# Will this change to a Trainium2 kernel pass its check?

The kernel runs 3 model parts in a row (starcoder3, gmlpb, pe) on the 8 cores of one Trainium2 chip. It is written with Tile and Bass and kept as a source tree under src/, which a build step joins into one file. The check builds it, runs it in the instruction-level simulator with the race detector on, and compares the outputs with a reference. The source before the change passes.

## The change

~~~diff
--- a/src/gmlp/order.py
+++ b/src/gmlp/order.py
@@ -8,25 +8,22 @@
     for b in (0, 1):
         enter.norm_in(s, b, x, ready)
         fill(s, 11 - 2 * b)
-        if b == 0:
-            eplan.load(s, ("w_k", "w_q", "w_v", "w_o", "w_up"), [s.m["wu_over"]])
-        else:
+        if b:
             down.own(s, 0, range(4, 5), s.down_ring, s.act)
         enter.turn(s, b, ring)
         enter.seed(s, b, big)
         fill(s, 2)
         enter.project(s, b, big)
         if b == 0:
-            plan.load_win(s, 1, 1, (0, 1), [s.m["sv"], (s.pe, s.pe.n)])
+            win0_over = (s.pe, s.pe.n)
         else:
-            eplan.load(s, ("w_down",), [s.m["sv"]])
             down.send_rows(s, 0, [s.m["sv"]])
         fill(s, 20)
         gate.mix(s, b, big)
         if b == 0:
-            plan.load_win(s, 1, 1, (2, 3), [s.m["gate"]])
-            plan.load_win(s, 1, 0, range(4), ())
+            eplan.load(s, ("w_k", "w_q", "w_v"), [s.m["gate"], win0_over])
             eplan.load_bias(s)
+            plan.load_wout(s, 1, 1, [s.m["wu_over"]])
             down.settle(s)
             down.send(s, 0, 4, 1, after=s.m["gate"])
         gate.seed(s, b, big, x, ready)
@@ -43,7 +40,10 @@
             down.send(s, 1)
         x = out
     gate.send(s, ready)
-    s.sp.wait(s.m["all1", 0])
+    eplan.load(s, ("w_o",), [s.m["all1", 0]])
+    for j in (4, 5):
+        down.load(s, j)
+    eplan.load(s, ("w_up", "w_down"), ())
     eplan.load_scale(s, s.els, "ls_a", None)
     eplan.load_scale(s, s.elm, "ls_m", None)
     s.m["block1_over"] = [(s.pe, s.pe.n), (s.dve, s.dve.n), (s.act, s.act.n)]
--- a/src/gmlp/plan.py
+++ b/src/gmlp/plan.py
@@ -2,8 +2,8 @@
 from src.common.plan import region
 from src.gmlp.config import N
 def place(s):
-    s.win = [region(s, "E").take(f"win{b}", [128, 2, 4, 1536]) for b in (0, 1)]
-    places = [[("C", 6144), ("C", 12288)], [("E", 24576), ("F", 15360)]]
+    s.win = [region(s, x).take(f"win{b}", [128, 2, 4, 1536]) for b, x in enumerate("EF")]
+    places = [[("C", 6144), ("C", 12288)], [("E", 24576), ("A", 15360)]]
     s.wout = [[region(s, *x).take(f"wout{b}_{h}", [128, 6, 512]) for h, x in enumerate(p)] for b, p in enumerate(places)]
     d = region(s, "D")
     s.wpos_raw = d.take("wpos_raw", [128, 4, 512])
@@ -23,8 +23,8 @@
     assert d.at_ <= d.first + 24 * 1024
     s.bin_rows, s.bout_rows = [s.rows_a, s.rows_c], [s.rows_a[96:97, :512], s.rows_a[96:97, 512:]]
 def load_first(s, after):
-    load_win(s, 0, 1, range(4), ())
-    load_win(s, 0, 0, range(4), after)
+    load_win(s, 0, 1)
+    load_win(s, 0, 0, after)
     load_wout(s, 1, 0)
 def load_wout(s, b, h, after=()):
     mark = s.stream.load(s.wout[b][h], rows(s.ins[N + f"w_out{b}"])[:, 6 * h : 6 * h + 6], after)
@@ -41,11 +41,9 @@
     s.m["gsbs"] = []
     for b in (0, 1):
         s.m["gsbs"] += [st.load(s.gs[b], ins[N + f"g_s{b}"].partition_broadcast(128)), st.load(s.bs[b], ins[N + f"b_s{b}"].partition_broadcast(128))]
-def load_win(s, b, side, ks, after):
-    s.sp.wait(*after)
+def load_win(s, b, side, after=()):
     w = rows(s.ins[N + f"w_in{b}"])[:, :, 1536 * side : 1536 * side + 1536]
-    for k in ks:
-        s.m.setdefault(("win", b, side), []).append(s.stream.load(s.win[b][:, side, k : k + 1], w[:, k : k + 1]))
+    s.m["win", b, side] = s.stream.slices(s.win[b][:, side], w, 2, after)
 def load_wpos1(s):
     s.m["wpos", 1] = s.stream.load(s.wpos_raw, rows(s.ins[N + "w_pos1"]), s.m["pos_turned", 0])
 def load_bias1(s):
--- a/src/pe/plan.py
+++ b/src/pe/plan.py
@@ -4,15 +4,14 @@
 from src.common.plan import region
 from src.pe.config import N, T, D, TILES
 def place(s):
-    f, a, c, d = region(s, "E"), region(s, "A"), region(s, "C", 6144), region(s, "D")
-    s.ew = {n: a.take("e" + n, [128, k, m]) for n, k, m in (("w_k", 8, 128), ("w_q", 8, 128), ("w_v", 8, 128), ("w_o", 8, 128), ("w_up", 8, 512), ("w_down", 4, D))}
+    f, a, c, d, e = region(s, "F"), region(s, "A", 21504), region(s, "C", 6144), region(s, "D"), region(s, "E")
+    s.ew = {n: e.take("e" + n, [128, k, m]) for n, k, m in (("w_k", 8, 128), ("w_q", 8, 128), ("w_v", 8, 128), ("w_o", 8, 128), ("w_up", 8, 512), ("w_down", 4, D))}
     s.all1 = c.take("all1", [128, 4, 512])
     s.emixall = c.take("emixall", [128, 8, T])
     s.els = c.take("els", [128, 128])
-    under = lambda x, name, shape, dtype=F32: region(s, "E", x).take(name, shape, dtype)
-    at = a.at_ - a.first
-    s.etmp = Ring([region(s, "A", at + 3072 * i).take(f"etmp{i}", [128, 2, T], F32) for i in range(2)])
-    s.ehT, s.eh2 = a.take("ehT", [128, 8, T]), a.take("eh2", [128, 8, T])
+    under = lambda x, name, shape, dtype=F32: region(s, "F", x).take(name, shape, dtype)
+    s.etmp = Ring([region(s, "A", 21504 + 3072 * i).take(f"etmp{i}", [128, 2, T], F32) for i in range(2)])
+    s.ehT, s.eh2, s.elm = a.take("ehT", [128, 8, T]), a.take("eh2", [128, 8, T]), a.take("elm", [48, D])
     s.erows = under(f.at_ - f.first, "erows", [2, 2, T], BF)
     s.eq, s.ek, s.evT = (f.take(n, [128, T]) for n in ("eq", "ek", "evT"))
     s.ev = f.take("ev", [128, TILES, 128])
@@ -28,7 +27,6 @@
     assert f.at_ - f.first <= 24 * 1024
     s.ejunk = region(s, "F", 24 * 1024 + 1792).take("ejunk", [128, 128])
     s.epart, s.egot, s.y2 = d.take("epart", [128, TILES, D]), d.take("egot", [128, TILES, D]), d.take("y2", [48, D])
-    s.elm = region(s, "F", 21504).take("elm", [48, D])
     s.ebo = region(s, "F", 24 * 1024 + 1536).take("ebo", [1, 128])
     s.all2 = [s.nc.dram_tensor(f"all2_{h}", [T, 512], s.y2.dtype) for h in range(2)]
     s.out1 = s.nc.dram_tensor("out1", [2, 512, 256], s.y2.dtype)
--- a/src/star/down.py
+++ b/src/star/down.py
@@ -8,7 +8,8 @@
     b = region(s, "B")
     s.wd = [b.take(f"wd{j}", [128, 6, 512]) for j in range(6)]
     s.bd80 = region(s, "F", 15360).take("bd80", [80, D])
-    s.part = [region(s, "F", 5120 * (j % SLOTS)).take(f"part{j}", [128, TILES, 512]) for j in range(6)]
+    s.part = [region(s, "C").take("part0", [128, TILES, 512])]
+    s.part += [region(s, "A", 5120 * (j % SLOTS)).take(f"part{j}", [128, TILES, 512]) for j in range(1, 6)]
     s.got = [region(s, "G", s.xown_byte + 4096).take("got0", [128, TILES, 512])]
     s.got += [region(s, x, at).take(f"got{j}", [128, TILES, 512]) for j, x, at in ((1, "B", 0), (2, "B", 6144), (3, "D", 24576), (4, "B", 12288), (5, "D", 14336))]
     s.y0 = region(s, "C").take("y0", [80, D])
@@ -35,7 +36,7 @@
         last = pe.e.matmul(ps, lhsT=s.hid[:, k, t * 128 : (t + 1) * 128], rhs=s.wd[j][:, k], start=k == 0, stop=k == 5)
     done = pe.mark(last)
     def empty():
-        over = (s.m["attention_over"], s.m["part_sent", j - SLOTS] if j >= SLOTS else None)
+        over = (s.m["attention_over"], s.m["part_sent", j - SLOTS] if j > SLOTS else None)
         clock.wait(done, *over)
         out = s.part[j][:, t]
         mark = clock.mark(clock.e.copy(out, ps) if clock is s.act else clock.e.tensor_copy(out, ps))
@@ -59,7 +60,7 @@
     js, first, rows = slice(j * 512, (j + 1) * 512), 16 * tiles[0], 16 * (tiles[-1] + 1)
     res = s.x2s.rearrange("p R f -> p (R f)")[:rows, js]
     b, ps, mark = fold(s, s.got[j], tiles, rows, s.m["got", j], ring, res, s.m["x2b"])
-    clock.wait(mark)
+    clock.wait(mark, *s.m["part_sent", 0])
     out, src = s.y0[first:rows, js], ps[first:]
     done = clock.mark(clock.e.copy(out, src) if clock is s.act else clock.e.tensor_copy(out, src))
     ring.give(b, done)
--- a/src/star/order.py
+++ b/src/star/order.py
@@ -122,10 +122,11 @@
     s.m["attention_over"] = [(s.pe, s.pe.n), (s.dve, s.dve.n), (s.act, s.act.n), (s.pool, s.pool.n), *s.m["mix_read"]]
     ring = B(2, 3, 4)
     s.down_ring = B(5, 6, 7)
+    norm2.turn(s, 2, s.flip_ring)
     for m in range(6):
         _whole(s, up.block(s, 0, m, ring))
-        if m in (1, 3, 5):
-            norm2.turn(s, 2 + m // 2, s.flip_ring)
+        if m in (1, 4):
+            norm2.turn(s, 3 + m // 3, s.flip_ring)
         if m == 1:
             norm2.normalise(s, 4)
     down.send_residual(s)
@@ -143,11 +144,9 @@
     gplan.load_second(s, [(s.pe, s.pe.n)])
     eplan.load_early(s, [(s.act, s.act.n)])
     down.add_bias(s)
-    for j in (2, 3):
-        down.load(s, j)
-    gplan.load_wout(s, 1, 1, [s.m["x2b"]])
-    for j in (4, 5):
-        down.load(s, j)
+    for side in (1, 0):
+        gplan.load_win(s, 1, side, [s.m["x2b"]])
+    down.load(s, 2)
     for m in range(6):
         _whole(s, up.block(s, 2, m, ring))
         if m == 1:
@@ -166,6 +165,7 @@
     s.sp.wait(*up2_over, *s.m["got", 0])
     gplan.load_wpos1(s)
     gplan.load_bias1(s)
+    down.load(s, 3)
     down.own(s, 0, range(4), s.down_ring, s.act)
 def _whole(s, steps):
     for _ in steps:
~~~

## Review

The diff moves win1 to region F, the e-weights to E, and elm and part1 to part5 to region A, inside which etmp, ehT and eh2 shift. Which other tiles in src/ are placed through region, and where is region itself defined?

~~~text
$ grep -rnE 'region\(|def region|under\(' src
src/pe/plan.py:7:    f, a, c, d = region(s, "E"), region(s, "A"), region(s, "C", 6144), region(s, "D")
src/pe/plan.py:12:    under = lambda x, name, shape, dtype=F32: region(s, "E", x).take(name, shape, dtype)
src/pe/plan.py:14:    s.etmp = Ring([region(s, "A", at + 3072 * i).take(f"etmp{i}", [128, 2, T], F32) for i in range(2)])
src/pe/plan.py:16:    s.erows = under(f.at_ - f.first, "erows", [2, 2, T], BF)
src/pe/plan.py:19:    s.espread = under(f.at_ - f.first, "espread", [128, 2, T])
src/pe/plan.py:23:    s.ewide = [None, under(f.at_ - f.first, "ewide1", [128, TILES, 128], BF)]
src/pe/plan.py:29:    s.ejunk = region(s, "F", 24 * 1024 + 1792).take("ejunk", [128, 128])
src/pe/plan.py:31:    s.elm = region(s, "F", 21504).take("elm", [48, D])
src/pe/plan.py:32:    s.ebo = region(s, "F", 24 * 1024 + 1536).take("ebo", [1, 128])
src/pe/plan.py:35:    g = region(s, "G", 2304, 4864)
src/pe/plan.py:38:    q = region(s, "G", s.xown_byte, s.xown_byte + 4096)
src/pe/plan.py:39:    r = region(s, "G", s.xown_byte + 8192, s.q_byte)
src/schedule.py:29:    g = s.g = region(s, "G")
src/schedule.py:37:    early = s.early = region(s, "B", 28 * 1024)
src/common/plan.py:12:def region(s, span, first=0, last=None):
src/gmlp/plan.py:5:    s.win = [region(s, "E").take(f"win{b}", [128, 2, 4, 1536]) for b in (0, 1)]
src/gmlp/plan.py:7:    s.wout = [[region(s, *x).take(f"wout{b}_{h}", [128, 6, 512]) for h, x in enumerate(p)] for b, p in enumerate(places)]
src/gmlp/plan.py:8:    d = region(s, "D")
src/gmlp/plan.py:13:    old = region(s, "G", s.xown_byte)
src/star/down.py:8:    b = region(s, "B")
src/star/down.py:10:    s.bd80 = region(s, "F", 15360).take("bd80", [80, D])
src/star/down.py:11:    s.part = [region(s, "F", 5120 * (j % SLOTS)).take(f"part{j}", [128, TILES, 512]) for j in range(6)]
src/star/down.py:12:    s.got = [region(s, "G", s.xown_byte + 4096).take("got0", [128, TILES, 512])]
src/star/down.py:13:    s.got += [region(s, x, at).take(f"got{j}", [128, TILES, 512]) for j, x, at in ((1, "B", 0), (2, "B", 6144), (3, "D", 24576), (4, "B", 12288), (5, "D", 14336))]
src/star/down.py:14:    s.y0 = region(s, "C").take("y0", [80, D])
src/star/first.py:7:    f, b, d = region(s, "F"), region(s, "B"), region(s, "D")
src/star/first.py:12:    s.ln_junk = region(s, "D", 18432).take("ln_junk", [128, D])
src/star/norm2.py:9:    t = region(s, "G", 2304, 2304 + 2560)
src/star/norm2.py:15:    s.h2 = region(s, "D").take("h2", [128, TILES, 8, 3, 128])
src/star/up.py:6:    s.wu = region(s, "A").take("wu", [128, 24, 768])
src/star/up.py:7:    q = region(s, "G", s.q_byte)
src/star/attend.py:7:    f = region(s, "F")
src/star/attend.py:11:    d = region(s, "D")
src/star/qkv.py:15:    s.x2s = region(s, "G", at).take("x2s", [80, 8, 384])
src/star/qkv.py:16:    c = region(s, "B", 18432)
src/star/out.py:6:    c, g = region(s, "C"), s.g
src/star/out.py:11:    tail = region(s, "F", 24 * 1024)
~~~

The grep pointed to region at src/common/plan.py:12 and lists tiles in every region, among them wu in A at src/star/up.py:6. How does region turn a letter and an offset into bytes, and how large is each region?

~~~text
$ cat -n src/common/plan.py | sed -n '1,60p'
1	from src.common.arena import Region
2	from src.common.kit import KB
3	SPANS = {
4	    "G": (0, 30),
5	    "A": (30, 66),
6	    "B": (66, 102),
7	    "C": (102, 120),
8	    "D": (120, 150),
9	    "E": (150, 180),
10	    "F": (180, 206),
11	}
12	def region(s, span, first=0, last=None):
13	    a, b = SPANS[span]
14	    return Region(s.arena, a * KB + first, a * KB + last if last else b * KB)
~~~

Lines 3 to 14 showed that region adds a byte offset to a span of G 30, A 36, B 36, C 18, D 30, E 30 or F 26 KB, and builds a Region without checking others. Following the diff's hunks in src/star/order.py: where do attention, the up blocks, the x2b mark and the new win1 loads stand in order?

~~~text
$ cat -n src/star/order.py | sed -n '96,175p'
96	    for u in range(18):
97	        if u < 15:
98	            attend.scores(s, u, s.score_ring)
99	            attend.start(s, u, s.score_ring)
100	        if u >= 3 and u % 3 == 2:
101	            attend.product(s, (u - 5) // 3, s.mix_ring)
102	            attend.send(s, (u - 5) // 3)
103	        if 1 <= u < 16:
104	            attend.finish(s, u - 1)
105	        if 2 <= u < 17:
106	            attend.turn(s, u - 2, s.flip_ring)
107	        yield
108	def back(s):
109	    B = s.banks.ring
110	    wo = B(0, 1)
111	    for _ in range(5):
112	        next(s.attention)
113	    for t in range(5):
114	        for third, _ in enumerate(out.tile(s, t, wo)):
115	            next(s.attention, None)
116	            if t in (2, 3) and third == 0:
117	                norm2.turn(s, t - 2, s.flip_ring)
118	        norm2.send_stats(s, t)
119	        if t:
120	            norm2.normalise(s, t - 1)
121	    s.preload(ACT.Gelu_apprx_tanh)
122	    s.m["attention_over"] = [(s.pe, s.pe.n), (s.dve, s.dve.n), (s.act, s.act.n), (s.pool, s.pool.n), *s.m["mix_read"]]
123	    ring = B(2, 3, 4)
124	    s.down_ring = B(5, 6, 7)
125	    for m in range(6):
126	        _whole(s, up.block(s, 0, m, ring))
127	        if m in (1, 3, 5):
128	            norm2.turn(s, 2 + m // 2, s.flip_ring)
129	        if m == 1:
130	            norm2.normalise(s, 4)
131	    down.send_residual(s)
132	    for m in range(6):
133	        _whole(s, up.block(s, 1, m, ring))
134	        if m == 0:
135	            up0_over = [(s.pe, s.pe.n)]
136	    s.sp.wait(s.m["h2", 4], *s.m["attention_over"], *(s.m["acc", 1, j] for j in range(3)), s.m["vT", 1], s.m["kv_read", 1])
137	    down.load(s, 0)
138	    down.load_bias(s, ())
139	    gplan.load_wpos0(s, up0_over)
140	    down.load(s, 1)
141	    for h in (0, 1):
142	        gplan.load_wout(s, 0, h)
143	    gplan.load_second(s, [(s.pe, s.pe.n)])
144	    eplan.load_early(s, [(s.act, s.act.n)])
145	    down.add_bias(s)
146	    for j in (2, 3):
147	        down.load(s, j)
148	    gplan.load_wout(s, 1, 1, [s.m["x2b"]])
149	    for j in (4, 5):
150	        down.load(s, j)
151	    for m in range(6):
152	        _whole(s, up.block(s, 2, m, ring))
153	        if m == 1:
154	            for t in range(3):
155	                _whole(s, down.partial(s, 0, t, s.down_ring, (s.dve, s.act)[t % 2]))
156	            down.send(s, 0, 0, 3)
157	    up2_over = [(s.pe, s.pe.n)]
158	    s.bulk = _bulk(s)
159	    fill(s, 24)
160	    down.settle(s)
161	    _whole(s, down.partial(s, 0, 3, s.down_ring, s.dve))
162	    down.send(s, 0, 3, 1)
163	    fill(s, 4)
164	    pos.turn(s, 0, B(1, 2))
165	    fill(s, 5)
166	    s.sp.wait(*up2_over, *s.m["got", 0])
167	    gplan.load_wpos1(s)
168	    gplan.load_bias1(s)
169	    down.own(s, 0, range(4), s.down_ring, s.act)
170	def _whole(s, steps):
171	    for _ in steps:
172	        pass
173	    down.settle(s)
174	def _bulk(s):
175	    for m in range(6):
~~~

The diff's hunks in src/star/down.py move part0 to C and part1 to part5 to A: who writes, sends and reads part, bd80, y0 and wd, and which waits guard them?

~~~text
$ cat -n src/star/down.py | sed -n '1,80p'
1	from src.common.fold import fold
2	from src.common.kit import ALU, rows
3	from src.common.plan import region
4	from src.star.config import N, CHUNKS, TILES, D
5	SLOTS = 3
6	ROWS = ((0, 1), (1, 2), (3, 2), (5, 1))
7	def place(s):
8	    b = region(s, "B")
9	    s.wd = [b.take(f"wd{j}", [128, 6, 512]) for j in range(6)]
10	    s.bd80 = region(s, "F", 15360).take("bd80", [80, D])
11	    s.part = [region(s, "F", 5120 * (j % SLOTS)).take(f"part{j}", [128, TILES, 512]) for j in range(6)]
12	    s.got = [region(s, "G", s.xown_byte + 4096).take("got0", [128, TILES, 512])]
13	    s.got += [region(s, x, at).take(f"got{j}", [128, TILES, 512]) for j, x, at in ((1, "B", 0), (2, "B", 6144), (3, "D", 24576), (4, "B", 12288), (5, "D", 14336))]
14	    s.y0 = region(s, "C").take("y0", [80, D])
15	    s.all0 = [s.nc.dram_tensor(f"all0_{r}", [2 * n, 640, 256], s.y0.dtype) for r, (_, n) in enumerate(ROWS)]
16	def load(s, j, after=()):
17	    s.m["wd", j] = s.stream.load(s.wd[j], rows(s.ins[N + "w_down"])[:, :, 512 * j : 512 * j + 512], after)
18	def load_bias(s, after):
19	    s.m["bd80"] = s.stream.load(s.bd80, s.ins[N + "b_down"].partition_broadcast(80), after)
20	def send_residual(s):
21	    s.m["x2s"] = s.exchange.scatter("x2", s.x2s, s.x2, "R (S p) i f -> S (i p) R f", [s.m["x2", t] for t in range(TILES)])
22	    s.m["residual_sent"] = s.exchange.read
23	def add_bias(s):
24	    x = s.x2s.rearrange("p R f -> p (R f)")
25	    s.dve.wait(s.m["x2s"], s.m["bd80"])
26	    s.m["x2b"] = s.dve.mark(s.dve.e.tensor_tensor(x, x, s.bd80, ALU.add))
27	def partial(s, j, t, ring, clock):
28	    pe = s.pe
29	    c = next(i for i, (f, n) in enumerate(CHUNKS) if f <= t < f + n)
30	    b, ps = ring.take(pe)
31	    pe.wait(s.m["hid", c], s.m["wd", j])
32	    for k in range(6):
33	        if k:
34	            yield
35	        last = pe.e.matmul(ps, lhsT=s.hid[:, k, t * 128 : (t + 1) * 128], rhs=s.wd[j][:, k], start=k == 0, stop=k == 5)
36	    done = pe.mark(last)
37	    def empty():
38	        over = (s.m["attention_over"], s.m["part_sent", j - SLOTS] if j >= SLOTS else None)
39	        clock.wait(done, *over)
40	        out = s.part[j][:, t]
41	        mark = clock.mark(clock.e.copy(out, ps) if clock is s.act else clock.e.tensor_copy(out, ps))
42	        ring.give(b, mark)
43	        s.m["partial", j, t] = mark
44	    s.unsettled = empty
45	    yield
46	def settle(s):
47	    empty, s.unsettled = s.unsettled, None
48	    if empty:
49	        empty()
50	def send(s, j, t0=0, n=TILES, after=None):
51	    marks = [s.m["partial", j, t] for t in range(t0, t0 + n)]
52	    if (j, t0) == (0, 0):
53	        marks.append(s.exchange.signal("free", [s.m["residual_sent"], *s.m["h_read"]]))
54	    tiles = slice(t0, t0 + n)
55	    mark = s.exchange.scatter(f"dn{j}_{t0}", s.got[j][:, tiles], s.part[j][:, tiles], "R (S p) i f -> S (R p) i f", [*marks, after])
56	    s.m.setdefault(("got", j), []).append(mark)
57	    s.m.setdefault(("part_sent", j), []).append(s.exchange.read)
58	def own(s, j, tiles, ring, clock):
59	    js, first, rows = slice(j * 512, (j + 1) * 512), 16 * tiles[0], 16 * (tiles[-1] + 1)
60	    res = s.x2s.rearrange("p R f -> p (R f)")[:rows, js]
61	    b, ps, mark = fold(s, s.got[j], tiles, rows, s.m["got", j], ring, res, s.m["x2b"])
62	    clock.wait(mark)
63	    out, src = s.y0[first:rows, js], ps[first:]
64	    done = clock.mark(clock.e.copy(out, src) if clock is s.act else clock.e.tensor_copy(out, src))
65	    ring.give(b, done)
66	    s.m["folded", j, tiles[0]] = mark
67	    s.m["y0", j] = [*s.m.get(("y0", j), []), done]
68	def send_rows(s, r, after=()):
69	    f, w = ROWS[r]
70	    out = s.all0[r][:, :, :].rearrange("c (i s p) f -> s i p c f", s=8, p=16)
71	    ready = [*(m for j in range(f, f + w) for m in s.m["y0", j]), *after]
72	    s.m["all0", r] = s.exchange.to_root(f"y0_{r}", lambda rank: [(out[rank], s.y0[:, f * 512 : (f + w) * 512])], ready)
~~~

Those lines showed part guarded by attention_over, and bd80 ended by x2b; the diff moves wd3 behind up2_over. Open hazards: y0 over part0 in C, win1 over F, part and ehT over A, ew over win0 and wout1_0 in E, late wd4 and wd5. From the diff's hunk in src/gmlp/order.py: which builds and waits surround the moved loads?

~~~text
$ cat -n src/gmlp/order.py | sed -n '1,70p'
1	from src.gmlp import enter, gate, plan, pos
2	from src.pe import plan as eplan
3	from src.star import down
4	from src.star.order import fill
5	def run(s):
6	    ring, big = s.banks.ring(1, 2), s.banks.ring(3, 4, 0)
7	    x, ready = s.y0[:64, :512], list(s.m["y0", 0])
8	    for b in (0, 1):
9	        enter.norm_in(s, b, x, ready)
10	        fill(s, 11 - 2 * b)
11	        if b == 0:
12	            eplan.load(s, ("w_k", "w_q", "w_v", "w_o", "w_up"), [s.m["wu_over"]])
13	        else:
14	            down.own(s, 0, range(4, 5), s.down_ring, s.act)
15	        enter.turn(s, b, ring)
16	        enter.seed(s, b, big)
17	        fill(s, 2)
18	        enter.project(s, b, big)
19	        if b == 0:
20	            plan.load_win(s, 1, 1, (0, 1), [s.m["sv"], (s.pe, s.pe.n)])
21	        else:
22	            eplan.load(s, ("w_down",), [s.m["sv"]])
23	            down.send_rows(s, 0, [s.m["sv"]])
24	        fill(s, 20)
25	        gate.mix(s, b, big)
26	        if b == 0:
27	            plan.load_win(s, 1, 1, (2, 3), [s.m["gate"]])
28	            plan.load_win(s, 1, 0, range(4), ())
29	            eplan.load_bias(s)
30	            down.settle(s)
31	            down.send(s, 0, 4, 1, after=s.m["gate"])
32	        gate.seed(s, b, big, x, ready)
33	        if b == 0:
34	            fill(s, 4)
35	            pos.turn(s, 1, ring)
36	            fill(s, 5)
37	        else:
38	            fill(s, 13)
39	        out = (s.gX, s.y1)[b]
40	        ready = gate.leave(s, b, s.banks.ring(1, 2, 3), out)
41	        down.settle(s)
42	        if b == 0:
43	            down.send(s, 1)
44	        x = out
45	    gate.send(s, ready)
46	    s.sp.wait(s.m["all1", 0])
47	    eplan.load_scale(s, s.els, "ls_a", None)
48	    eplan.load_scale(s, s.elm, "ls_m", None)
49	    s.m["block1_over"] = [(s.pe, s.pe.n), (s.dve, s.dve.n), (s.act, s.act.n)]
~~~

The diff's hunk in src/pe/plan.py shifts ew, ehT, eh2, elm and the under tiles: at which offsets does each tile lie, and what do load, load_early and load_scale wait for?

~~~text
$ cat -n src/pe/plan.py | sed -n '1,80p'
1	from src.common import softmax
2	from src.common.clock import Ring
3	from src.common.kit import BF, F32, rows
4	from src.common.plan import region
5	from src.pe.config import N, T, D, TILES
6	def place(s):
7	    f, a, c, d = region(s, "E"), region(s, "A"), region(s, "C", 6144), region(s, "D")
8	    s.ew = {n: a.take("e" + n, [128, k, m]) for n, k, m in (("w_k", 8, 128), ("w_q", 8, 128), ("w_v", 8, 128), ("w_o", 8, 128), ("w_up", 8, 512), ("w_down", 4, D))}
9	    s.all1 = c.take("all1", [128, 4, 512])
10	    s.emixall = c.take("emixall", [128, 8, T])
11	    s.els = c.take("els", [128, 128])
12	    under = lambda x, name, shape, dtype=F32: region(s, "E", x).take(name, shape, dtype)
13	    at = a.at_ - a.first
14	    s.etmp = Ring([region(s, "A", at + 3072 * i).take(f"etmp{i}", [128, 2, T], F32) for i in range(2)])
15	    s.ehT, s.eh2 = a.take("ehT", [128, 8, T]), a.take("eh2", [128, 8, T])
16	    s.erows = under(f.at_ - f.first, "erows", [2, 2, T], BF)
17	    s.eq, s.ek, s.evT = (f.take(n, [128, T]) for n in ("eq", "ek", "evT"))
18	    s.ev = f.take("ev", [128, TILES, 128])
19	    s.espread = under(f.at_ - f.first, "espread", [128, 2, T])
20	    s.exn = Ring([f.take(f"exn{i}", [128, 512]) for i in range(3)])
21	    s.epT = Ring([f.take(f"epT{i}", [128, TILES, T]) for i in range(2)])
22	    s.e_soft = softmax.rings(f, "esm", T)
23	    s.ewide = [None, under(f.at_ - f.first, "ewide1", [128, TILES, 128], BF)]
24	    s.ehown, s.emix = f.take("ehown", [128, T]), f.take("emix", [128, T])
25	    s.ex2, s.exown = f.take("ex2", [128, TILES, 128]), f.take("exown", [128, TILES, 128])
26	    s.ehid, s.ex2s = f.take("ehid", [128, 4, T]), f.take("ex2s", [48, 8, 128])
27	    s.ehn = Ring([f.take(f"ehn{i}", [128, 128]) for i in range(2)])
28	    assert f.at_ - f.first <= 24 * 1024
29	    s.ejunk = region(s, "F", 24 * 1024 + 1792).take("ejunk", [128, 128])
30	    s.epart, s.egot, s.y2 = d.take("epart", [128, TILES, D]), d.take("egot", [128, TILES, D]), d.take("y2", [48, D])
31	    s.elm = region(s, "F", 21504).take("elm", [48, D])
32	    s.ebo = region(s, "F", 24 * 1024 + 1536).take("ebo", [1, 128])
33	    s.all2 = [s.nc.dram_tensor(f"all2_{h}", [T, 512], s.y2.dtype) for h in range(2)]
34	    s.out1 = s.nc.dram_tensor("out1", [2, 512, 256], s.y2.dtype)
35	    g = region(s, "G", 2304, 4864)
36	    s.ecos, s.esin = g.take("ecos", [128, T]), g.take("esin", [128, T])
37	    s.eraw = [g.take(f"eraw{i}", [128, TILES, 32]) for i in range(2)]
38	    q = region(s, "G", s.xown_byte, s.xown_byte + 4096)
39	    r = region(s, "G", s.xown_byte + 8192, s.q_byte)
40	    s.ewide[0] = r.take("ewide0", [128, TILES, 128])
41	    s.e_rope = [Ring([x.take(f"erope_{n}{i}", [128, T]) for i in range(2)]) for n, x in zip("sab", (q, q, r))]
42	    s.est, s.egot_st, s.etot = q.take("est", [128, TILES, 2], F32), q.take("egot_st", [128, 8, TILES, 2], F32), q.take("etot", [128, TILES, 2], F32)
43	    s.egb, s.egw, s.evals = q.take("egb", [128, 8, 2]), q.take("egw", [128, 4, 2], F32), q.take("evals", [128, TILES, 2], F32)
44	    s.ehilo = q.take("ehilo", [128, TILES, 2, 2])
45	    s.esmall, s.eln = q.take("esmall", [128, 3, TILES], F32), q.take("eln", [128, TILES, 8], F32)
46	def load_early(s, after):
47	    st, ins = s.stream, s.ins
48	    s.m["etab"] = [st.load(r, ins[N + n].rearrange("(p t) w -> p t w", p=128), after) for n, r in zip(("cos", "sin"), s.eraw)]
49	    s.m["ebo"] = st.load(s.ebo, ins[N + "b_o"].unsqueeze(0))
50	def load_bias(s):
51	    s.m["ebd"] = s.stream.load(s.rows_c[96:97, :], s.ins[N + "b_down"].unsqueeze(0))
52	def load(s, names, after):
53	    s.sp.wait(*after)
54	    for n in names:
55	        s.m["e", n] = s.stream.load(s.ew[n], rows(s.ins[N + n]))
56	def load_scale(s, out, name, after):
57	    s.m["e" + name] = s.stream.load(out, s.ins[N + name].partition_broadcast(out.shape[0]), [after])
58	def store_y1(s):
59	    ready = [s.m["all1", 0], s.m["all1", 3]]
60	    for c in range(2):
61	        s.m["out1"] = s.stream.load(s.out1[c].rearrange("(i p) f -> p i f", p=128), s.all1[:, :, 256 * c : 256 * c + 256], ready)
~~~

The moved etmp, eh2, elm and ew tiles belong to src/pe, where a pe/order.py is likely to stand beside pe/plan.py: in which order are their readers and writers built?

~~~text
$ cat -n src/pe/order.py | sed -n '1,80p'
1	from src.common import consts
2	from src.common.kit import ACT
3	from src.pe import attend, enter, mlp, out, plan, qkv
4	from src.star import down
5	from src.star.order import fill
6	def run(s):
7	    B = s.banks.ring
8	    own = lambda j, ring: down.own(s, j, range(5), ring, s.act)
9	    consts.build_late(s)
10	    s.preload(ACT.Exp)
11	    qkv.tables(s, B(1, 2))
12	    own(1, s.down_ring)
13	    fill(s, 26)
14	    enter.own_columns(s, s.pid["pool"])
15	    plan.store_y1(s)
16	    down.settle(s)
17	    down.send(s, 2, after=s.m["all1", 0])
18	    down.send(s, 3)
19	    enter.normalise(s, [B(i) for i in (1, 2, 3, 4)])
20	    own(2, s.down_ring)
21	    down.send_rows(s, 1)
22	    big, small = B(1, 2), B(3, 4)
23	    sr, tr, mr = B(0, 2), B(3, 4), B(1)
24	    k, q = qkv.block(s, "w_k", big), qkv.block(s, "w_q", big)
25	    qkv.evacuate(s, "w_k", k, big, small)
26	    v = qkv.block(s, "w_v", big)
27	    qkv.evacuate(s, "w_q", q, big, small)
28	    qkv.evacuate(s, "w_v", v, big, small)
29	    for u in range(9):
30	        if u < 6:
31	            attend.scores(s, u, sr)
32	            attend.start(s, u, sr)
33	            fill(s, 3 if u else 5)
34	        if 1 <= u < 7:
35	            attend.finish(s, u - 1)
36	        if u == 1:
37	            qkv.turn_v(s, small)
38	        if u == 6:
39	            down.settle(s)
40	            down.send(s, 4)
41	        if u in (5, 8):
42	            attend.product(s, (u - 5) // 3, mr)
43	        if u == 7:
44	            fill(s, 4)
45	        if 2 <= u < 8:
46	            attend.turn(s, u - 2, tr)
47	    attend.send(s)
48	    s.preload(ACT.Gelu_apprx_tanh)
49	    own_ring, out_ring = B(0, 1), B(2, 3)
50	    own(3, own_ring)
51	    fill(s, 12)
52	    out.weight_sums(s, B(4))
53	    for t in range(3):
54	        out.tile(s, t, out_ring)
55	    out.send_stats(s)
56	    fill(s, 3)
57	    out.send_x2(s, B(4))
58	    own(4, own_ring)
59	    fill(s, 99)
60	    down.settle(s)
61	    down.send(s, 5)
62	    out.statistics(s, [B(3), B(4)])
63	    down.send_rows(s, 2, [s.m["eh2"]])
64	    mlp.up(s, B(1, 2, 3, 4))
65	    out.send_residual(s)
66	    own(5, own_ring)
67	    down.send_rows(s, 3)
68	    mlp.down(s, B(4, 5, 6, 7))
69	    mlp.own(s, B(1, 2))
~~~

Those lines showed the build order of pe; the diff has part, pe tiles and weights trading regions, y0 and part0 starting at the same byte, and wd4 and wd5 queued behind all1. Undecided marks from the diff: where are slices, wu_over, win, gate, sv, all1 and exchange.read set, and who reads ew, win, wout, elm, and at what D?

~~~text
$ grep -rnE 'def (slices|load|take|scatter|to_root|__init__)\b|wu_over|"win"|m\["(sv|gate)"|m\["all1"|self\.read\b|Region\(|s\.ew\[|s\.win\b|s\.wout\b|s\.elm|"eh2"|^N, T|^D\b|^T\b.*=|D = |"eln|m\["e"|m\["els' src
src/pe/config.py:2:T, D, TILES = 384, 1024, 3
src/pe/config.py:5:HEAD = (slice(0, 64), slice(64, 128))
src/pe/mlp.py:8:        pe.wait(s.m["e", "w_up"], s.m["eh2"])
src/pe/mlp.py:10:            last = pe.e.matmul(ps[:, :T], lhsT=s.ew["w_up"][:, k, m * 128 : (m + 1) * 128], rhs=s.eh2[:, k], start=k == 0, stop=k == 7)
src/pe/mlp.py:30:            pe.wait(s.m["e", "w_down"], s.m["ehid"])
src/pe/mlp.py:32:                last = pe.e.matmul(ps, lhsT=s.ehid[:, k, t * 128 : (t + 1) * 128], rhs=s.ew["w_down"][:, k, j * 512 : (j + 1) * 512], start=k == 0, stop=k == 3)
src/pe/mlp.py:45:    dve.wait(mark, s.m["els_m"], s.m["ex2s"])
src/pe/mlp.py:48:        m = dve.mark(dve.e.tensor_tensor(s.y2[:, js], ps[64 * j : 64 * j + 48, :], s.elm[:, js], ALU.mult))
src/pe/order.py:17:    down.send(s, 2, after=s.m["all1", 0])
src/pe/order.py:63:    down.send_rows(s, 2, [s.m["eh2"]])
src/pe/plan.py:15:    s.ehT, s.eh2 = a.take("ehT", [128, 8, T]), a.take("eh2", [128, 8, T])
src/pe/plan.py:31:    s.elm = region(s, "F", 21504).take("elm", [48, D])
src/pe/plan.py:45:    s.esmall, s.eln = q.take("esmall", [128, 3, TILES], F32), q.take("eln", [128, TILES, 8], F32)
src/pe/plan.py:52:def load(s, names, after):
src/pe/plan.py:55:        s.m["e", n] = s.stream.load(s.ew[n], rows(s.ins[N + n]))
src/pe/plan.py:57:    s.m["e" + name] = s.stream.load(out, s.ins[N + name].partition_broadcast(out.shape[0]), [after])
src/pe/plan.py:59:    ready = [s.m["all1", 0], s.m["all1", 3]]
src/pe/enter.py:8:    s.pool.wait(s.m["all1", 0], s.m["block1_over"])
src/pe/enter.py:12:    dve.wait(s.m["all1", 0], s.m["block1_over"])
src/pe/qkv.py:11:    pe.wait(s.m["e", name])
src/pe/qkv.py:14:        last = pe.e.matmul(ps[:, :T], lhsT=s.ew[name][:, k], rhs=s.ehT[:, k], start=k == 0, stop=k == 7)
src/pe/out.py:9:    pe.wait(s.m["ebo"], s.m["e", "w_o"])
src/pe/out.py:13:        last = pe.e.matmul(o, lhsT=s.emixall[:, k, t * 128 : (t + 1) * 128], rhs=s.ew["w_o"][:, k], start=False, stop=k == 7)
src/pe/out.py:16:    dve.wait(done, s.m["els_a"], s.m["exown"])
src/pe/out.py:39:    s.m["eh2"] = s.exchange.gather("eh", s.eh2, s.ehown, "R p t -> S p R t", [mark])
src/pe/out.py:45:    pe.wait(ready, s.m["e", "w_up"])
src/pe/out.py:48:            last = pe.e.matmul(ps[:, 2 * m : 2 * m + 2], lhsT=s.ew["w_up"][:, k, m * 128 : (m + 1) * 128], rhs=s.egb[:, k], start=k == 0, stop=k == 7)
src/common/clock.py:2:    def __init__(self, tc, name):
src/common/clock.py:11:    def __init__(self, tc, engine, name):
src/common/clock.py:28:    def __init__(self, slots):
src/common/clock.py:30:    def take(self, clock):
src/common/arena.py:5:    def __init__(self, nc, stack):
src/common/arena.py:22:    def __init__(self, arena, first, last):
src/common/arena.py:24:    def take(self, name, shape, dtype=BF):
src/common/banks.py:3:    def __init__(self, arena):
src/common/banks.py:9:    def __init__(self, banks, ids):
src/common/banks.py:11:    def take(self, clock):
src/common/stream.py:4:    def __init__(self, tc, sp):
src/common/stream.py:8:    def load(self, out, in_, after=()):
src/common/stream.py:15:    def slices(self, out, in_, step, after=()):
(78 lines in all)
~~~

That grep, cut at 40 of 78 lines, showed pe D as 1024, so ew ends at 2048*4+8192+8192 = 24576 bytes of E, below wout1_0; win and wu_over stayed unshown. From send_residual in src/star/down.py and the win hunk: where do x2, win and wout lie, and who reads and waits for them?

~~~text
$ grep -rnE 's\.(win|wout|wu|x2)\b|"(win|wout)"|s\.x2,|"x2"|"wu_over"\] =|"gate"\] =|"sv"\] =|partial\(|"all1", .*\] =|c\.take|residual_sent|def _bulk' src
src/pe/plan.py:9:    s.all1 = c.take("all1", [128, 4, 512])
src/pe/plan.py:10:    s.emixall = c.take("emixall", [128, 8, T])
src/pe/plan.py:11:    s.els = c.take("els", [128, 128])
src/common/softmax.py:13:    ci, c = r.c.take(dve)
src/gmlp/pos.py:12:        clock.wait(done, s.m["residual_sent"], s.m["h_read"], s.m["folded", 0, 0] if b else None)
src/gmlp/gate.py:30:    s.m["gate"] = s.exchange.scatter(f"gate{b}", s.gate, s.mixed, "R (S p) i f -> S (i p) R f", marks)
src/gmlp/gate.py:57:    pe.wait(s.m["wout", b])
src/gmlp/gate.py:61:            last = pe.e.matmul(ps[64 * h : 64 * h + 64, :256], lhsT=s.gpT[:, k], rhs=s.wout[b][k // 6][:, k % 6, 256 * h : 256 * h + 256], start=False, stop=k == 11)
src/gmlp/gate.py:71:        s.m["all1", first] = s.exchange.gather(f"y1_{first}", out, in_, "R (i p) f -> S (R p) i f", ready, p=16)
src/gmlp/plan.py:5:    s.win = [region(s, "E").take(f"win{b}", [128, 2, 4, 1536]) for b in (0, 1)]
src/gmlp/plan.py:7:    s.wout = [[region(s, *x).take(f"wout{b}_{h}", [128, 6, 512]) for h, x in enumerate(p)] for b, p in enumerate(places)]
src/gmlp/plan.py:30:    mark = s.stream.load(s.wout[b][h], rows(s.ins[N + f"w_out{b}"])[:, 6 * h : 6 * h + 6], after)
src/gmlp/plan.py:31:    s.m.setdefault(("wout", b), []).append(mark)
src/gmlp/plan.py:48:        s.m.setdefault(("win", b, side), []).append(s.stream.load(s.win[b][:, side, k : k + 1], w[:, k : k + 1]))
src/gmlp/enter.py:44:            pe.wait(s.m["ghT"], s.m["win", b, side])
src/gmlp/enter.py:47:                    last = pe.e.matmul(ps[64 * h : 64 * h + 64, :256], lhsT=s.ghT[:, k], rhs=s.win[b][:, side, k, 512 * j + 256 * h : 512 * j + 256 * h + 256], start=False, stop=k == 3)
src/gmlp/enter.py:65:    s.m["sv"] = s.exchange.scatter(f"sv{b}", s.sv, v, "R (i p) (S f) -> S (R p) i f", [done], p=16)
src/star/down.py:21:    s.m["x2s"] = s.exchange.scatter("x2", s.x2s, s.x2, "R (S p) i f -> S (i p) R f", [s.m["x2", t] for t in range(TILES)])
src/star/down.py:22:    s.m["residual_sent"] = s.exchange.read
src/star/down.py:27:def partial(s, j, t, ring, clock):
src/star/down.py:53:        marks.append(s.exchange.signal("free", [s.m["residual_sent"], *s.m["h_read"]]))
src/star/norm2.py:17:    s.m["stats", t] = s.exchange.gather(f"st{t}", s.norm_got[t], s.norm_st[:, t], "R p t -> S p R t", [s.m["x2", t]])
src/star/norm2.py:22:    mark = dve.mark(dve.e.tensor_scalar(hn, s.x2[:, t], c[:, 0:1], c[:, 3:4], ALU.subtract, ALU.mult))
src/star/order.py:155:                _whole(s, down.partial(s, 0, t, s.down_ring, (s.dve, s.act)[t % 2]))
src/star/order.py:161:    _whole(s, down.partial(s, 0, 3, s.down_ring, s.dve))
src/star/order.py:174:def _bulk(s):
src/star/order.py:178:    s.m["wu_over"] = (s.pe, s.pe.n)
src/star/order.py:181:        yield from down.partial(s, j, t, s.down_ring, s.act)
src/star/up.py:6:    s.wu = region(s, "A").take("wu", [128, 24, 768])
src/star/up.py:10:    s.m["wu"] = s.stream.slices(s.wu, rows(s.ins[N + "w_up"]), 4)
src/star/up.py:21:        last = pe.e.matmul(ps[:, :w], lhsT=s.wu[:, k, m * 128 : (m + 1) * 128], rhs=s.h2[:, f : f + n, k // 3, k % 3], start=k == 0, stop=k == 23)
src/star/qkv.py:17:    s.wkv_own = c.take("wkv_own", [128, 25, 64])
src/star/qkv.py:18:    s.kv_own = [c.take(f"kv_own{p}", [64 * h, n // h]) for p, ((_, n), h) in enumerate(zip(PASSES, HALVES))]
src/star/qkv.py:19:    s.kv_all = [c.take(f"kv_all{p}", [128, 2, h, n // h]) for p, ((_, n), h) in enumerate(zip(PASSES, HALVES))]
src/star/out.py:7:    s.wo = c.take("wo", [128, 24, 384])
src/star/out.py:10:    s.x2 = g.take("x2", [128, TILES, 384])
src/star/out.py:34:    x2 = dve.mark(dve.e.scalar_tensor_tensor(s.x2[:, t], ps[:, :384], 1.0, s.xown[:, t], ALU.mult, ALU.add, accum_out=st[:, 0:1]))
src/star/out.py:36:    act.wait(x2, s.m.get(("x2", t - 1)))
src/star/out.py:37:    s.m["x2", t] = act.mark(act.e.activation(s.junk, s.x2[:, t], ACT.Square, accum_out=st[:, 1:2]))
~~~

It showed x2 in g, wo in C, wu in A with wu_over set in _bulk after line 177, and project reading both win sides before win0_over. The wd3 and wd4 loads must precede their partials, and turn moved: which yields, chunk widths and bulk loops set that order, and who lies in D beside h2?

~~~text
$ grep -rnE 'yield|CHUNKS =|flip_ring =|range\(6\)|for .*for |for j, t|if .*% |s\.h2\b|= d\.take|d\.take\(|def turn|def fill|def block|next\(s\.bulk' src/star
src/star/down.py:9:    s.wd = [b.take(f"wd{j}", [128, 6, 512]) for j in range(6)]
src/star/down.py:11:    s.part = [region(s, "F", 5120 * (j % SLOTS)).take(f"part{j}", [128, TILES, 512]) for j in range(6)]
src/star/down.py:32:    for k in range(6):
src/star/down.py:34:            yield
src/star/down.py:45:    yield
src/star/down.py:71:    ready = [*(m for j in range(f, f + w) for m in s.m["y0", j]), *after]
src/star/first.py:11:    s.hT = (d.take("hTa", [128, 24, 384]), d.take("hTb", [128, 24, 256]))
src/star/first.py:38:    for k in range(6):
src/star/first.py:67:def turn(s, t, ring):
src/star/first.py:93:        e = helper if k % 4 == 3 else s.pool
src/star/config.py:7:CHUNKS = ((0, 1), (1, 2), (3, 1), (4, 1))
src/star/norm2.py:15:    s.h2 = region(s, "D").take("h2", [128, TILES, 8, 3, 128])
src/star/norm2.py:24:def turn(s, t, ring):
src/star/norm2.py:37:    s.m["h2", t] = s.exchange.gather(f"h{t}", s.h2[:, t], s.hown[t], "R p h t -> S p R h t", [mark])
src/star/order.py:100:        if u >= 3 and u % 3 == 2:
src/star/order.py:107:        yield
src/star/order.py:125:    for m in range(6):
src/star/order.py:132:    for m in range(6):
src/star/order.py:151:    for m in range(6):
src/star/order.py:175:    for m in range(6):
src/star/order.py:177:        yield from up.block(s, 3, m, s.down_ring)
src/star/order.py:179:    for j, t in [(0, 4)] + [(j, t) for j in range(1, 6) for t in range(5)]:
src/star/order.py:181:        yield from down.partial(s, j, t, s.down_ring, s.act)
src/star/order.py:182:def fill(s, n):
src/star/order.py:185:        next(s.bulk, None)
src/star/up.py:11:def block(s, c, m, ring):
src/star/up.py:18:        if k and k % 4 == 0:
src/star/up.py:19:            yield
src/star/up.py:21:        last = pe.e.matmul(ps[:, :w], lhsT=s.wu[:, k, m * 128 : (m + 1) * 128], rhs=s.h2[:, f : f + n, k // 3, k % 3], start=k == 0, stop=k == 23)
src/star/up.py:28:    yield
src/star/attend.py:5:UNITS = [(t, h) for t in range(TILES) for h in range(3)]
src/star/attend.py:12:    s.mixall = [d.take(f"mixall{t}", [128, 8, 3, 128]) for t in range(TILES)]
src/star/attend.py:22:    need = [s.m["qk", p, j] for p in range(1 if t < 3 else 2) for j in (None, h)]
src/star/attend.py:37:def turn(s, u, ring):
src/star/qkv.py:14:    s.rope_a, s.rope_b = (Ring([g.take(f"rope_{n}{i}", [128, 384]) for i in range(2)]) for n in "ab")
src/star/qkv.py:47:def block(s, p, j, ring):
src/star/qkv.py:57:        if j is not None and k % 8 == 7 and k < 23:
src/star/qkv.py:58:            yield
src/star/qkv.py:60:    yield i, ps
src/star/qkv.py:68:        return [(s.kv_all[p][to, v, h], s.kv_own[p][64 * h + 32 * v : 64 * h + 32 * v + 32, :]) for v in range(2) for h in range(HALVES[p])]
(44 lines in all)
~~~

Up.block yields 6 per m, so bulk is 36+6 units, then 30 per j: partial(4) starts after unit 42+90 = 132, while 33+42+44 = 119 units are filled before wd4. From slices in the win hunk and part_sent: what does slices return, how does load wait, and what is exchange.read?

~~~text
$ grep -rnE '\bread\b|step|self\.sp|self\.i\b|def (load|slices|wait|mark|scatter|gather|signal|flat)|seen|\.wait\(.*(after|ready)|in after|isinstance|return \[|self\.slots|self\.queues|marks\.append|at_|arena\.' src/common
src/common/clock.py:13:        self.e, self.seen = engine, {}
src/common/clock.py:14:    def wait(self, *marks):
src/common/clock.py:18:            if isinstance(mark, list):
src/common/clock.py:22:            if self.seen.get(count.name, 0) < n:
src/common/clock.py:24:                self.seen[count.name] = n
src/common/clock.py:25:    def mark(self, ins):
src/common/clock.py:29:        self.slots, self.credit, self.n = slots, [[] for _ in slots], 0
src/common/clock.py:35:        i = self.n % len(self.slots)
src/common/clock.py:39:        return i, self.slots[i], marks
src/common/norm.py:5:    d.wait(*ready)
src/common/norm.py:15:    s.dve.wait(ready)
src/common/arena.py:23:        self.arena, self.first, self.last, self.at_ = arena, first, last, first
src/common/arena.py:28:        t = self.arena.at(name, self.at_, shape, dtype)
src/common/arena.py:29:        self.at_ += (n + 31) // 32 * 32
src/common/arena.py:30:        assert self.at_ <= self.last, (name, self.at_, self.last)
src/common/arena.py:33:        self.at_ = self.first
src/common/banks.py:4:        self.ap = [b[:, :] for b in arena.banks]
src/common/stream.py:5:        self.sp, self.n = sp, 0
src/common/stream.py:8:    def load(self, out, in_, after=()):
src/common/stream.py:10:        self.sp.wait(self.last[lane], *after)
src/common/stream.py:11:        mark = self.lanes[lane].add(self.sp.e.dma_start(out=out, in_=in_), 16)
src/common/stream.py:15:    def slices(self, out, in_, step, after=()):
src/common/stream.py:17:        for k in range(0, total, step):
src/common/stream.py:18:            n = min(step, total - k)
src/common/state.py:15:        self.sp = Clock(tc, nc.sync, "sp")
src/common/state.py:16:        self.stream = Stream(tc, self.sp)
src/common/rope.py:14:        marks.append(mark)
src/common/rope.py:22:        marks.append(act.mark(act.e.copy(out.rearrange("f (p t) -> f t p", t=tiles), src)))
src/common/rope.py:28:    pe.wait(ready, rot_ready)
src/common/rope.py:31:    dve.wait(ready, *tables)
src/common/vectors.py:12:def load(s):
src/common/fold.py:17:    pe.wait(ready, s.m["comb"])
src/common/fold.py:27:    pe.wait(ready)
src/common/exchange.py:18:        self.pool.wait(*after)
src/common/exchange.py:20:        self.last[i] = self.read = lane.expect(self.pool.e.remote_dma_broadcast_local_sem_inc)
src/common/exchange.py:22:    def signal(self, name, after=()):
src/common/exchange.py:25:        self.pool.wait(*after)
src/common/exchange.py:29:    def gather(self, name, out, in_, pattern, after=(), **sizes):
src/common/exchange.py:31:    def scatter(self, name, out, in_, pattern, after=(), **sizes):
src/common/exchange.py:45:            for count, n in after:
(42 lines in all)
~~~

Line 37 of src/star/norm2.py gathers hown into every core's h2, over mixall in D, and the diff moves turn earlier: which marks do turn and normalise wait for, and where are hn and hown kept?

~~~text
$ cat -n src/star/norm2.py | sed -n '6,40p'
6	from src.common.vectors import col
7	from src.star.config import N, TILES, D
8	def place(s):
9	    t = region(s, "G", 2304, 2304 + 2560)
10	    s.norm_st = t.take("norm_st", [128, TILES, 2], F32)
11	    s.norm_got = [t.take(f"norm_got{i}", [128, 8, 2], F32) for i in range(TILES)]
12	    s.norm_c = [t.take(f"norm_c{i}", [128, 7], F32) for i in range(TILES)]
13	    s.hn = Ring([t.take(f"hn{i}", [128, 384]) for i in range(2)])
14	    s.hown = [s.g.take(f"hown{i}", [128, 3, 128]) for i in range(TILES)]
15	    s.h2 = region(s, "D").take("h2", [128, TILES, 8, 3, 128])
16	def send_stats(s, t):
17	    s.m["stats", t] = s.exchange.gather(f"st{t}", s.norm_got[t], s.norm_st[:, t], "R p t -> S p R t", [s.m["x2", t]])
18	def normalise(s, t):
19	    dve, c = s.dve, s.norm_c[t]
20	    norm.finish1(s, s.norm_got[t], c, D, s.m["stats", t])
21	    slot, hn = s.hn.take(dve)
22	    mark = dve.mark(dve.e.tensor_scalar(hn, s.x2[:, t], c[:, 0:1], c[:, 3:4], ALU.subtract, ALU.mult))
23	    s.m["hn", t] = (slot, hn, mark)
24	def turn(s, t, ring):
25	    pe = s.pe
26	    slot, hn, mark = s.m["hn", t]
27	    b, ps = ring.take(pe)
28	    pe.wait(mark)
29	    for m in range(3):
30	        last = pe.e.transpose(half(ps)[:, m * 128 : (m + 1) * 128], hn[:, m * 128 : (m + 1) * 128], s.c["ident"])
31	    done = pe.mark(last)
32	    s.hn.give(slot, done)
33	    s.dve.wait(done)
34	    for m in range(3):
35	        mark = s.dve.mark(s.dve.e.tensor_scalar(s.hown[t][:, m], half(ps)[:, m * 128 : (m + 1) * 128], col(s, N + "g_m", m), col(s, N + "b_m", m), ALU.mult, ALU.add))
36	    ring.give(b, mark)
37	    s.m["h2", t] = s.exchange.gather(f"h{t}", s.h2[:, t], s.hown[t], "R p h t -> S p R h t", [mark])
38	    s.m["h_read"] = [*s.m.get("h_read", []), s.exchange.read]
~~~

Clock.wait was shown in part and line 10 of stream in full: Stream.load waits for its lane and after, and Exchange sets read per lane; the return of slices did not show. In norm2.py, turn waits for hn, and each core's stats follow its own x2, so the earlier gather into h2 stays ordered.

## Verdict

1. The change gives win1 its own place in F, moves the pe tiles of E to F, ew to E, and part1 to part5 to A, and defers wd3 to wd5.
2. E: ew ends at 8192+8192+8192 = 24576, where wout1_0 starts. w_k, w_q and w_v wait for gate and win0_over, taken after project read both win sides; the rest follow on SP.
3. F: win1 ends at 24576, below ebo. SP waits for attention_over (star/order.py:136), then x2b, which ends bd80. The pe tiles there likely follow block1_over, as pe/enter.py:8-12 waits.
4. A: parts end at 15360, wout1_1 at 21504, ehT at 27648, eh2 at 33792, elm at 35840, inside 36864. wu is read by PE before wu_over; part1 follows later PE matmuls.
5. C: wo is covered by attention_over. y0 over part0 now waits for part_sent 0, and part0 tile 4 starts at 4096, beyond what own(0) writes.
6. Order weighs most: bulk runs 36+6+90 = 132 units before partial(4), but 119 are filled when wd4 is loaded; partial(3) starts after 102, wd3 loads after 33. No cycle results.
7. The earlier turn follows normalise and stats from each core, so mixall is over; chunk 1 holds tiles 1 and 2.
8. Open: the return of slices and the exchange lane counters were not read; wu already uses slices, so the risk is likely small.

Forecast: passes.

## The check

~~~text
tile_stack_starcoder3_gmlpb_pe.py: 39 modules, 1848 lines
Relative error of output 0 in the simulator: 5.228e-03
Relative error of output 1 in the simulator: 7.930e-03
Relative error of output 2 in the simulator: 8.590e-03
1 passed
~~~

## What the pass rests on

The check passed on the changed kernel, though that does not show why. The new part_sent wait in own of src/star/down.py is the candidate, and src/common/exchange.py:20 sets read per lane: does a got mark also imply that a core's own sends were read, which would make that wait redundant?

~~~text
$ cat -n src/common/exchange.py | sed -n '1,62p'
1	from concourse.replica_groups import CoreAddress, get_dma_mask_from_physical, logical_to_physical_core_id
2	from src.common.clock import Count
3	LANES = 6
4	ROOT_TOTAL = 96
5	class Exchange:
6	    def __init__(self, tc, pool):
7	        self.tc, self.pool, self.n = tc, pool, 0
8	        self.lanes = [Count(tc, f"sent{i}") for i in range(LANES)]
9	        self.last = [None] * LANES
10	    def _lane(self):
11	        i = self.n % LANES
12	        self.n += 1
13	        self.pool.wait(self.last[i])
14	        return i, self.lanes[i]
15	    def _send(self, name, out, in_, after, sizes, **form):
16	        arrived = Count(self.tc, "x_" + name)
17	        i, lane = self._lane()
18	        self.pool.wait(*after)
19	        self.pool.e.remote_dma_broadcast_einops(out, in_, arrived.sem, lane.sem, sizes=sizes or None, **form)
20	        self.last[i] = self.read = lane.expect(self.pool.e.remote_dma_broadcast_local_sem_inc)
21	        return arrived.expect(16)
22	    def signal(self, name, after=()):
23	        arrived = Count(self.tc, "x_" + name)
24	        i, lane = self._lane()
25	        self.pool.wait(*after)
26	        ins = self.pool.e.remote_sem_update_broadcast(arrived.sem, lane.sem).ins
27	        self.last[i] = lane.expect(ins.local_sem_inc())
28	        return arrived.expect(ins.remote_sem_inc())
29	    def gather(self, name, out, in_, pattern, after=(), **sizes):
30	        return self._send(name, out, in_, after, sizes, repeat=pattern)
31	    def scatter(self, name, out, in_, pattern, after=(), **sizes):
32	        return self._send(name, out, in_, after, sizes, rearrange=pattern)
33	    def to_root(self, name, parts_of, after=()):
34	        n = len(parts_of(0))
35	        return self._direct(name, lambda rank: [(0, out, in_) for out, in_ in parts_of(rank)], 16 * n, ROOT_TOTAL * n, after, True)
36	    def to_group(self, name, parts_of, after=()):
37	        near = lambda rank: [(4 * (rank // 4) + r, out, in_) for out, in_ in parts_of(rank) for r in range(4)]
38	        n = 16 * len(near(0))
39	        return self._direct(name, near, n, n, after, False)
40	    def _direct(self, name, sends_of, most, total, after, to_root):
41	        arrived = Count(self.tc, "x_" + name)
42	        i, lane = self._lane()
43	        local, arrivals = {}, [0] * 8
44	        for arm in self.pool.e.switch_core_id():
45	            for count, n in after:
46	                self.pool.e.wait_ge(count.sem, n)
47	            rank, base = arm.logical % 8, arm.logical - arm.logical % 8
48	            engines = 0
49	            for to, out, in_ in sends_of(rank):
50	                phys = logical_to_physical_core_id(base + to, arm.node_id_4)
51	                peer, mask = CoreAddress.from_physical(phys), get_dma_mask_from_physical(arm.pa.phys, phys)
52	                self.pool.e.remote_dma(out, in_, arrived.sem, lane.sem, peer.pnc, peer.rid, mask)
53	                engines += mask.bit_count()
54	                if rank not in local:
55	                    arrivals[to] += mask.bit_count()
56	            local[rank] = engines
57	            if engines < most:
58	                self.pool.e.nop().then_inc(lane.sem, most - engines)
59	            if to_root and rank:
60	                self.pool.e.nop().then_inc(arrived.sem, total)
61	        assert all(a == total or not a for a in arrivals), arrivals
62	        self.last[i] = self.read = lane.expect(most)
~~~

Lines 16 to 21 of src/common/exchange.py answer it: _send returns the arrived count, while read is a separate lane count raised at the sender, so a got mark does not by itself say that the own sends were read. What does the check report when own in src/star/down.py no longer waits for part_sent 0?

The wait for part_sent 0 in own lets ACT overwrite C with y0 only after the sends dn0_0 and dn0_3 have read part0. Both tiles begin at byte 0 of C, and y0 columns of j = 0 share bytes 0 to 1024 with part0 tile 0. A got mark counts arrivals from senders, not the reads of a core's own sends, which the lane count of Exchange.read tracks. Without the wait nothing that was read orders ACT's write behind the DMA's read of part0, so the race detector should report the pair.

~~~diff
--- a/src/star/down.py
+++ b/src/star/down.py
@@ -60,7 +60,7 @@
     js, first, rows = slice(j * 512, (j + 1) * 512), 16 * tiles[0], 16 * (tiles[-1] + 1)
     res = s.x2s.rearrange("p R f -> p (R f)")[:rows, js]
     b, ps, mark = fold(s, s.got[j], tiles, rows, s.m["got", j], ring, res, s.m["x2b"])
-    clock.wait(mark, *s.m["part_sent", 0])
+    clock.wait(mark)
     out, src = s.y0[first:rows, js], ps[first:]
     done = clock.mark(clock.e.copy(out, src) if clock is s.act else clock.e.tensor_copy(out, src))
     ring.give(b, done)
~~~

The kernel likely builds, and the race detector should stop the run with a RaceCondition in C between the remote DMA's read of part0 from send and the ACT copy into y0 in own.

~~~text
tile_stack_starcoder3_gmlpb_pe.py: 39 modules, 1848 lines
E   concourse.bass_interp.WorkerRaceCondition: Worker process crashed during simulation: 1 (exit code 1), 2 (exit code 1), 4 (exit code 1), 5 (exit code 1), 6 (exit code 1), 8 (exit code 1)
E   Worker 1 raised bass_rust.RaceCondition: Single-core race (core 0)
E   WRITE(timed_kernel/y0_213) without proper synchronization with prior op READ(timed_kernel/part0_201) that updates sent2 to 304, but this WRITE only waited on sent2 >= 288. The prior op reads the source of core 0's remote-DMA group 42: 6 of 8 directions arrived; core 0 semaphore 144: arrival value 2, this WRITE is ordered after 16; core 4 semaphore 144: arrival value 2, this WRITE is ordered after 0; core 1 semaphore 144: arrival value 2, this WRITE is ordered after 0; core 3 semaphore 144: arrival value 4, this WRITE is ordered after 0; core 7 semaphore 144: arrival value 4, this WRITE is ordered after 0; core 5 semaphore 144: arrival value 4, this WRITE is ordered after 0 (semaphore values counted in increments since the start of the program).
E   Prior Instruction I-16672 :  PL RemoteDMABroadcastHostgenTriggerAnt wait:S[x_free]>=16 out=[dt.bfloat16@timed_kernel/got0_207_set:[[2560, 128], [1, 1536]]] in=[dt.bfloat16@timed_kernel/part0_201_set:[[2560, 128], [1, 1536]]] contiguous_bytes=3072 remote_sem=144 remote_sem_name=x_dn0_0 local_sem_update=SyncUpdate(sync_type='semaphore', id=118, ant_name='sent2', update_mode='sem-add-imm', update_value=16, update_reg=None) src_stride_d=4194304 src_stride_i=262144 src_stride_j=0 dst_stride_s=4194304 dst_stride_i=262144 dst_stride_j=0 dim_i=16 dim_j=1 dst_shared=False cce=0 cce_dtype=0 replica_group_size=8 port_peer_only=False  layer=timed_kernel
E   Current Instruction I-16996 : ACT TensorCopy wait:S[pe]>=113 out=[dt.bfloat16@timed_kernel/y0_213_set:[[3072, 64], [1, 512]]] in=[dt.float32@bank6_set:[[512, 64], [1, 512]]]  update:S[act]++1 layer=timed_kernel
E   Prior READ AP: PhysicalAccessPattern(ap=[[2560, 16], [1, 1536]], offset=0, dtype=dt.bfloat16, dynamic_ap_info=None, memref='timed_kernel/part0_201', memsetref='timed_kernel/part0_201_set', shape_register=None, bass_ap=None)
E   Current WRITE AP: PhysicalAccessPattern(ap=[[3072, 64], [1, 512]], offset=0, dtype=dt.bfloat16, dynamic_ap_info=None, memref='timed_kernel/y0_213', memsetref='timed_kernel/y0_213_set', shape_register=None, bass_ap=None)
E   Shadow view of prior READ:1310
E   Shadow view of current WRITE:1385
E   Prior Instruction Traceback:
E     File "test_sim_stack_starcoder3_gmlpb_pe.py", line 1161, in test_tile_stack_starcoder3_gmlpb_pe
E       _rtest()
E     File "test_sim_stack_starcoder3_gmlpb_pe.py", line 867, in test_tile_stack_starcoder3_gmlpb_pe
E       _ret = tile_stack_starcoder3_gmlpb_pe_kernel(tc, ins, outs)
E     File "src/main.py:16, in tile_stack_starcoder3_gmlpb_pe_kernel
E       schedule__run(tc, {k: whole(v) for k, v in ins.items()}, [whole(o) for o in outs])
E     File "src/schedule.py:22, in schedule__run
E       star_order__back(s)
E     File "src/star/order.py:155, in star_order__back
E       star_down__send(s, 0, 0, 3)
E     File "src/star/down.py:56, in star_down__send
E       mark = s.exchange.scatter(f"dn{j}_{t0}", s.got[j][:, tiles], s.part[j][:, tiles], "R (S p) i f -> S (R p) i f", [*marks, after])
E     File "src/common/exchange.py:32, in scatter
E       return self._send(name, out, in_, after, sizes, rearrange=pattern)
E     File "src/common/exchange.py:19, in _send
E       self.pool.e.remote_dma_broadcast_einops(out, in_, arrived.sem, lane.sem, sizes=sizes or None, **form)
E     File "concourse/bass.py", line 830, in remote_dma_broadcast_einops
E   Current Instruction Traceback:
E     File "test_sim_stack_starcoder3_gmlpb_pe.py", line 1161, in test_tile_stack_starcoder3_gmlpb_pe
E       _rtest()
E     File "test_sim_stack_starcoder3_gmlpb_pe.py", line 867, in test_tile_stack_starcoder3_gmlpb_pe
E       _ret = tile_stack_starcoder3_gmlpb_pe_kernel(tc, ins, outs)
E     File "src/main.py:16, in tile_stack_starcoder3_gmlpb_pe_kernel
E       schedule__run(tc, {k: whole(v) for k, v in ins.items()}, [whole(o) for o in outs])
E     File "src/schedule.py:22, in schedule__run
E       star_order__back(s)
E     File "src/star/order.py:169, in star_order__back
E       star_down__own(s, 0, range(4), s.down_ring, s.act)
E     File "src/star/down.py:65, in star_down__own
E       done = clock.mark(clock.e.copy(out, src) if clock is s.act else clock.e.tensor_copy(out, src))
E   caused by RuntimeError: in instruction I-16996: OpDebugInfo(OpDebugInfoData { op_name: None, tensorizer_id: None, filename: Some("tile_stack_starcoder3_gmlpb_pe.py"), lineno: Some(692), bass_funcname: Some("star_down__own"), kernel_name: Some("test_tile_stack_starcoder3_gmlpb_pe:timed_kernel"), 
E   (The other workers' errors are in this exception's `raised`, and on stderr.)
1 failed
~~~

## Why

In src/star/down.py, the change puts part0 at the start of region C, where y0 also begins. The added wait for part_sent 0 in own places ACT's write of y0 behind the sends' reads of part0. With it the changed kernel passed; with only that wait removed, worker 1 raised RaceCondition: the read of part0 by send dn0_0 brings sent2 to 304, while the write of y0 had waited only for sent2 >= 288. The runs do not isolate the moves into E, F and A, the later loads of wd3, wd4 and wd5, or the earlier norm2.turn. With part0 in F and y0 in C, own passed without a part_sent wait; with both at the first byte of C, the version with that wait passed and the one without it failed.

Read before the verdict: src/common/plan.py:1-60, src/star/order.py:96-175, src/star/down.py:1-80, src/gmlp/order.py:1-70, src/pe/plan.py:1-80, src/pe/order.py:1-80, src/star/norm2.py:6-40.
